# Will this change to a Trainium2 kernel pass its check?

The kernel runs 3 model parts in a row (sdxl, openelm, qwen317) on the 8 cores of one Trainium2 chip. It is written with Tile and Bass and kept as a source tree under src/, which a build step joins into one file. The check builds it, runs it in the instruction-level simulator with the race detector on, and compares the outputs with a reference. The source before the change passes.

## The change

~~~diff
--- a/src/schedule.py
+++ b/src/schedule.py
@@ -35,6 +35,19 @@
 def sdxl(k):
     load.columns(k)
     k.find_index()
+    sem, n = k.tc.alloc_semaphore("dbg"), 0
+    for phase, (run, even) in enumerate(((None, 0), (None, 1), (800, 0), (800, 1), (1600, 0), (1600, 1))):
+        if even:
+            for i in range(3):
+                src = k.ins["sdxl_w_c" + "qo"[i % 2]][640 * (i // 2 % 2) : 640 * (i // 2 % 2) + 640, :].rearrange("(p m) n -> p (m n)", m=5)
+                kw = {"max_dma_last_dim": run} if run else {}
+                k.nc.sync.dma_start(out=k.tile(f"dbg{i}")[:], in_=src, cond=k.pid % 2 == 0, **kw)
+            continue
+        with k.tc.tile_critical(name=f"dbg{phase}", done={(sem, 48): [k.tile("dbg0"), k.tile("dbg1"), k.tile("dbg2")]}):
+            for i in range(3):
+                src = k.ins["sdxl_w_c" + "qo"[i % 2]][640 * (i // 2 % 2) : 640 * (i // 2 % 2) + 640, :].rearrange("(p m) n -> p (m n)", m=5)
+                kw = {"max_dma_last_dim": run} if run else {}
+                k.nc.sync.dma_start(out=k.tile(f"dbg{i}")[:], in_=src, **kw).then_inc(sem, 16)
     load.x_tiles(k)
     consts.early(k, cfg.EPS)
     qkv.prepare(k)
--- a/src/sdxl/plan.py
+++ b/src/sdxl/plan.py
@@ -7,6 +7,9 @@
     return Use(name, buffer, shape, AT[first], AT[last], at)
 CONSTANTS = [
     region("ident", [128], BF16, "start", "end"),
+    region("dbg0", [6400], BF16, "start", "start"),
+    region("dbg1", [6400], BF16, "start", "start"),
+    region("dbg2", [6400], BF16, "start", "start"),
     region("zeros", [512], BF16, "start", "end"),
     region("minus_half", [1], F32, "start", "end"),
     region("mark", [1], F32, "start", "end"),
~~~

## Review

The change adds three start-phase tiles dbg0 to dbg2 and a semaphore dbg with six phases of DMA loads in src/schedule.py, between find_index and load.x_tiles. What stands before and after that place in the function sdxl?

~~~text
$ cat -n src/schedule.py | sed -n '1,80p'
1	from src.common import consts, vectors
2	from src.common.arena import Arena
3	from src.common.core import Core
4	from src.common.exchange import Exchange
5	from src.common.order import Filler, warm
6	from src.common.pipeline import Sems
7	from src.common.stages import AT
8	from src.common.stream import Stream
9	from src.openelm import attn as o_attn
10	from src.openelm import ffn as o_ffn
11	from src.openelm import inputs as o_inputs
12	from src.openelm import load as o_load
13	from src.openelm import plan as o_plan
14	from src.openelm import qkv as o_qkv
15	from src.qwen317 import ffn as q_ffn
16	from src.qwen317 import inputs as q_inputs
17	from src.qwen317 import load as q_load
18	from src.qwen317 import plan as q_plan
19	from src.sdxl import ckv, crossattn, ffn, ln1, load, oproj, qkv, selfattn
20	from src.sdxl import config as cfg
21	from src.sdxl.plan import REGIONS, USES
22	LOADS = [
23	    "s_wk", "s_wv", "s_mem", "s_wq", "s_wo", "s_wckv",
24	    *[f"s_w{n}{j}{part}" for n in ("cq", "co") for part in range(2) for j in range(2)],
25	    *[f"s_w{n}{j}" for n in ("gate", "up", "down") for j in range(2)],
26	    "o_wq0", "o_wq1", "o_wkv", "o_wo0", "o_wo1", "o_wo2", *[f"o_w{n}{c}" for n in ("gate", "up", "down") for c in range(2)],
27	    *[f"q_wgate{j}" for j in range(6)], *[f"q_wup{j}" for j in range(6)], *[f"q_wdown{n}{m}" for n in range(2) for m in range(6)],
28	]
29	def at(k, stage):
30	    k.arena.now = AT[stage]
31	    k.stream.pump()
32	def resume(k, stage, early=False, behind=None):
33	    k.stream.gate([[*gate, *filter(None, [behind])] for gate in k.exchange.gates(early)])
34	    at(k, stage)
35	def sdxl(k):
36	    load.columns(k)
37	    k.find_index()
38	    load.x_tiles(k)
39	    consts.early(k, cfg.EPS)
40	    qkv.prepare(k)
41	    load.pad(k)
42	    k.exchange.open(sends=19)
43	    consts.moves(k)
44	    k.later = load.own_rows(k) + o_load.rope_inputs(k) + o_load.mask_inputs(k) + o_load.gains(k)
45	    k.nc.gpsimd.tensor_copy(k.tile("s_cols32")[:], k.tile("s_cols")[:])
46	    k.stream.pump(until="s_wckv")
47	    k.stream.small("vectors", vectors.load(k) + o_load.head_gains(k))
48	    k.arena.set_banks(tr=(0, 1, 6, 7), warm=(5,))
49	    at(k, "s_ln1")
50	    warm(k, 20)
51	    ln1.run(k)
52	    consts.sums(k)
53	    at(k, "s_qkv")
54	    k.arena.set_banks(tr=(0, 1), mm=(2, 3, 4, 5), acc=(6, 7), stat=(7,), row=(2, 3, 4, 5), wide_row=(2, 4), warm=(6,))
55	    qkv.run(k)
56	    k.stream.gate([[k.nc.gpsimd.memset(k.tile("mark")[:], 0.0)]])
57	    at(k, "s_attn")
58	    selfattn.attend(k)
59	    k.arena.now = AT["s_ckv"]
60	    ckv.project(k)
61	    issued = k.nc.gpsimd.memset(k.tile("mark")[:], 0.0)
62	    k.exchange.settle(2)
63	    x1 = oproj.begin(k)
64	    warm(k, 2)
65	    resume(k, "s_oproj", behind=issued)
66	    oproj.self_out(k, x1)
67	    k.exchange.settle()
68	    at(k, "s_cq")
69	    crossattn.queries(k)
70	    at(k, "s_cattn")
71	    crossattn.attend(k)
72	    at(k, "s_co")
73	    oproj.cross_out(k)
74	    at(k, "s_ln3")
75	    ffn.norm_and_gather(k)
76	    resume(k, "s_ffn1")
77	    k.arena.set_banks(tr=(0, 1), mm=(4, 5, 2, 3), wide=(6,), stat=(7,), warm=(7,))
78	    ffn.keep(k, 0, ffn.begin(k, 0, "mm", more=False))
79	    y1 = ffn.begin(k, 1, "wide")
80	    for which in ("vectors", "vectors3"):
~~~

The change adds three regions to CONSTANTS in src/sdxl/plan.py. What do the arguments of region mean, and which other regions live at the start step?

~~~text
$ cat -n src/sdxl/plan.py | sed -n '1,80p'
1	from src.common.arena import Region, Use
2	from src.common.core import BF16, F32, P
3	from src.common.stages import AT
4	def region(name, shape, dtype, first, last, load=None):
5	    return Region(name, [P, *shape], dtype, AT[first], AT[last], load and AT[load])
6	def use(name, buffer, shape, first, last, at=0):
7	    return Use(name, buffer, shape, AT[first], AT[last], at)
8	CONSTANTS = [
9	    region("ident", [128], BF16, "start", "end"),
10	    region("zeros", [512], BF16, "start", "end"),
11	    region("minus_half", [1], F32, "start", "end"),
12	    region("mark", [1], F32, "start", "end"),
13	    region("ones", [128], BF16, "start", "q_in"),
14	    region("ones32", [128], F32, "start", "s_ln3"),
15	    region("eps_row", [2], F32, "start", "s_ln3"),
16	    region("regroup", [64], BF16, "start", "s_oproj"),
17	    region("by_piece", [128], BF16, "start", "q_in"),
18	    region("vectors_rows", [128], BF16, "start", "s_ffn1"),
19	    region("vectors3_rows", [384], BF16, "start", "s_ffn1"),
20	    region("vectors5_rows", [640], BF16, "start", "s_oproj"),
21	    region("vectors", [11], F32, "s_ffn1", "q_in"),
22	    region("vectors3", [15], F32, "s_ffn1", "q_in"),
23	    region("vectors5", [40], F32, "s_oproj", "s_ln3"),
24	    region("bias_rows", [3, 1280], BF16, "start", "q_in"),
25	    region("group_sums", [3, 128], F32, "s_ln1", "end"),
26	    region("sums_tmp", [64], F32, "s_ln1", "s_ln1"),
27	    region("spread", [4, 128], F32, "start", "q_in"),
28	]
29	SMALL = [
30	    region("s_cols", [2, 10], BF16, "start", "s_qkv"),
31	    region("s_cols32", [2, 10], F32, "start", "s_qkv"),
32	    region("s_xown", [1280], BF16, "start", "s_oproj"),
33	]
34	WEIGHTS = [
35	    *[region(f"s_w{n}", [10, 320], BF16, "start", "s_qkv") for n in "qkv"],
36	    region("s_mem", [2048], BF16, "start", "s_ckv"),
37	    region("s_wckv", [2, 16, 160], BF16, "start", "s_ckv"),
38	    region("s_wo", [3, 1280], BF16, "start", "s_attn"),
39	    *[region(f"s_wcq{j}{part}", [2 + part, 1280], BF16, "start", "s_cq", "s_attn") for j in range(2) for part in range(2)],
40	    *[region(f"s_wco{j}{part}", [2 + part, 1280], BF16, "s_attn", "s_co", "s_oproj") for j in range(2) for part in range(2)],
41	    *[region(f"s_w{n}{j}", [5, 640], BF16, "s_oproj", "o_wo") for n in ("gate", "up") for j in range(2)],
42	    *[region(f"s_wdown{n}", [3 - n, 1280], BF16, "s_cq", "o_ffn0", "s_ffn1") for n in range(2)],
43	]
44	WORK = [
45	    *[region(f"s_xt{t}", [1280], BF16, "start", "s_ln1") for t in range(2)],
46	    *[region(f"s_xn{t}", [1280], BF16, "s_ln1", "s_ln1") for t in range(2)],
47	    *[region(f"s_ln1_small{t}", [32], F32, "s_ln1", "s_ln1") for t in range(2)],
48	    region("s_hT", [10, 256], BF16, "s_ln1", "s_qkv"),
49	    region("s_QT", [3, 256], BF16, "s_qkv", "s_attn"),
50	    region("s_kv", [1418], BF16, "start", "s_attn"),
51	    *[region(f"s_P{n}", [512], BF16, "s_attn", "s_attn") for n in range(4)],
52	    *[region(f"s_PT{n}", [4, 128], BF16, "s_attn", "s_attn") for n in range(4)],
53	    region("s_nmax", [10], F32, "s_attn", "s_attn"),
54	    region("s_rec", [10], F32, "s_attn", "s_attn"),
55	    region("s_mix", [2, 320], BF16, "s_attn", "s_attn"),
56	    *[region(f"s_mixT{par}", [3, 128], BF16, "s_attn", "s_attn") for par in range(2)],
57	    *[region(f"s_op{par}", [4, 320], BF16, "s_attn", "s_oproj") for par in range(2)],
58	    region("s_own_rows", [2, 2, 128], BF16, "start", "s_oproj"),
59	    region("s_memT", [16, 128], BF16, "s_qkv", "s_ckv"),
60	    region("s_ckv", [2, 160], BF16, "s_ckv", "s_cq"),
61	    *[region(f"s_c{n}", [1280], BF16, "s_cq", "s_cq") for n in "kv"],
62	    region("s_kcT", [10, 128], BF16, "s_cq", "s_cattn"),
63	    region("s_Vc", [20, 65], BF16, "s_cq", "s_cattn"),
64	    *[region(f"s_x{n}", [640], F32, a, b) for n, a, b in ((1, "s_oproj", "s_co"), (2, "s_co", "q_in"))],
65	    region("s_ln2_small", [32], F32, "s_oproj", "s_oproj"),
66	    region("s_h2", [640], BF16, "s_oproj", "s_oproj"),
67	    region("s_h2T", [5, 128], BF16, "s_oproj", "s_cq"),
68	    region("s_qc", [640], BF16, "s_cq", "s_cq"),
69	    region("s_qcT", [5, 128], BF16, "s_cq", "s_cattn"),
70	    region("s_cmax", [10], F32, "s_cattn", "s_cattn"),
71	    region("s_crec", [10], F32, "s_cattn", "s_cattn"),
72	    region("s_Pc", [10, 128], BF16, "s_cattn", "s_cattn"),
73	    region("s_PcT", [10, 128], BF16, "s_cattn", "s_cattn"),
74	    region("s_mixc", [640], BF16, "s_cattn", "s_cattn"),
75	    region("s_mixcT", [5, 128], BF16, "s_cattn", "s_co"),
76	    region("s_ln2_t", [5, 128], F32, "s_oproj", "s_oproj"),
77	    region("s_ln3_t", [10, 32], F32, "s_ln3", "s_ln3"),
78	    region("s_ln3_small", [32], F32, "s_ln3", "s_ln3"),
79	    region("s_h3", [640], BF16, "s_ln3", "s_ln3"),
80	    *[region(f"s_h3T{n}", [10, 32 if n == "0" else 16], BF16, "s_ln3", "s_red1") for n in ("10", "11", "0")],
~~~

The lists give the place of the change at lines 36 to 38 of src/schedule.py, and region arguments as name, shape, type, first and last step, and load. How does src/common/arena.py place regions and hand out tiles?

~~~text
$ cat -n src/common/arena.py | sed -n '1,71p'
1	from concourse import mybir
2	from src.common.stages import ORDER
3	SBUF_BYTES = 191 * 1024
4	BANKS = 8
5	BANK_BYTES = 2048
6	SIZES = {mybir.dt.float32: 4, mybir.dt.bfloat16: 2}
7	class Region:
8	    def __init__(self, name, shape, dtype, first, last, load=None):
9	        self.name, self.shape, self.dtype, self.first, self.last, self.offset = name, shape, dtype, first, last, None
10	        self.load = first if load is None else load
11	        size = SIZES[dtype]
12	        for n in shape[1:]:
13	            size *= n
14	        self.bytes = -(-size // 32) * 32
15	    def meets(self, other):
16	        return self.first <= other.last and other.first <= self.last
17	class Use:
18	    def __init__(self, name, buffer, shape, first, last, at=0):
19	        self.name, self.buffer, self.shape, self.first, self.last, self.at, self.size = name, buffer, shape, first, last, at, 1
20	        for n in shape:
21	            self.size *= n
22	    def view(self, tile):
23	        dims = "abcd"[: len(self.shape)]
24	        sizes = dict(zip(dims, self.shape))
25	        return tile[:, self.at : self.at + self.size].rearrange(f"p ({' '.join(dims)}) -> p {' '.join(dims)}", **sizes)
26	    def meets(self, other):
27	        apart = self.at >= other.at + other.size or other.at >= self.at + self.size
28	        return self.buffer == other.buffer and not apart and self.first <= other.last and other.first <= self.last
29	WEIGHTS = [(1, 1), (1, 0.5), (0.5, 0.5), (2, 1), (1, 2), (0, 1), (1, 0), (0.25, 0.5), (0.5, 1)]
30	def pack(regions, capacity=SBUF_BYTES):
31	    for n, (a, b) in enumerate(WEIGHTS):
32	        try:
33	            return place(sorted(regions, key=lambda r: -(r.bytes**a) * (r.last - r.first + 1) ** b), capacity)
34	        except MemoryError as e:
35	            if n == len(WEIGHTS) - 1:
36	                raise e
37	def place(regions, capacity):
38	    placed = []
39	    for r in regions:
40	        busy = sorted((o.offset, o.offset + o.bytes) for o in placed if o.meets(r))
41	        at = 0
42	        for lo, hi in busy:
43	            if at + r.bytes <= lo:
44	                break
45	            at = max(at, hi)
46	        if at + r.bytes > capacity:
47	            raise MemoryError(f"no room for {r.name} ({r.bytes} bytes, stages {r.first} to {r.last}) at {at}")
48	        r.offset = at
49	        placed.append(r)
50	    return {r.name: r for r in regions}
51	class Arena:
52	    def __init__(self, sbuf, psum, regions, uses):
53	        self.sbuf, self.psum, self.regions, self.now, self.serial = sbuf, psum, pack(regions), 0, 0
54	        self.banks, self.turn, self.uses = {}, {}, {u.name: u for u in uses}
55	        for u in uses:
56	            for other in uses:
57	                assert u is other or not u.meets(other), f"{u.name} and {other.name} meet in {u.buffer}"
58	    def check(self, name):
59	        r = self.uses[name] if name in self.uses else self.regions[name]
60	        assert r.first <= self.now <= r.last, f"{name} is planned for {ORDER[r.first]} to {ORDER[r.last]}, not {ORDER[self.now]}"
61	    def tile(self, name):
62	        r = self.regions[name]
63	        return self.sbuf.tile(list(r.shape), r.dtype, name=name, offset=r.offset)
64	    def set_banks(self, **groups):
65	        self.banks, self.turn = groups, dict.fromkeys(groups, 0)
66	    def bank(self, group, shape, dtype=mybir.dt.float32):
67	        choice = self.banks[group]
68	        first = choice[self.turn[group] % len(choice)]
69	        self.turn[group] += 1
70	        self.serial += 1
71	        return self.psum.tile(list(shape), dtype, name=f"{group}_{self.serial}", offset=first * BANK_BYTES)
~~~

src/common/arena.py places regions by first fit, refuses an overflow of 191 KiB with a MemoryError, and makes a tile at a fixed offset in line 63. Does k.tile in src/common/core.py cache that tile, and where do k.pid and k.find_index come from?

~~~text
$ cat -n src/common/core.py | sed -n '1,34p'
1	from concourse import mybir
2	from src.common.order import after
3	BF16, F32 = mybir.dt.bfloat16, mybir.dt.float32
4	ACT = mybir.ActivationFunctionType
5	ALU = mybir.AluOpType
6	X = mybir.AxisListType.X
7	P = 128
8	CORES = 8
9	class Core:
10	    def __init__(self, tc, ins, outs):
11	        self.tc, self.nc, self.ins, self.outs = tc, tc.nc, ins, outs
12	        self.tiles = {}
13	    def tile(self, name):
14	        self.arena.check(name)
15	        use = self.arena.uses.get(name)
16	        if use:
17	            return use.view(self.tile(use.buffer))
18	        if name not in self.tiles:
19	            self.tiles[name] = self.arena.tile(name)
20	        return self.tiles[name]
21	    def whole(self, name):
22	        self.arena.check(name)
23	        return self.tile(self.arena.uses[name].buffer if name in self.arena.uses else name)
24	    def bank(self, group, shape, dtype=F32):
25	        return self.arena.bank(group, shape, dtype)
26	    def find_index(self):
27	        self.pid, self.pool_pid, self.act_pid = (e.partition_id() for e in (self.nc.sync, self.nc.gpsimd, self.nc.scalar))
28	    def store(self, out, in_, engine="s", behind=()):
29	        queue, pid = {"s": (self.nc.sync, self.pid), "a": (self.nc.scalar, self.act_pid), "p": (self.nc.gpsimd, self.pool_pid)}[engine]
30	        made = queue.dma_start(out=out, in_=in_, cond=pid == 0)
31	        for inst in behind:
32	            after(self.tc, made.ins, inst, "seen early, or the exit waits for it")
33	    def copy(self, engine, out, in_):
34	        return (self.nc.scalar.copy if engine == "a" else self.nc.vector.tensor_copy)(out, in_)
~~~

src/common/core.py caches the tiles in lines 18 to 20, so each phase rewrites the same three tiles, and k.pid is the partition id on nc.sync. What do the docs say of tile_critical and its done argument?

~~~text
$ grep -rnE 'done=|tile_critical' docs
(library or docs, not printed)
~~~

The docs point to docs/trainium-docs/programming-models/02-tile.md, lines 118 to 160, where each section's done values are taken relative to its own start, which lets several sections use one semaphore. What does that page ask of tiles, values and later accesses?

~~~text
$ cat -n docs/trainium-docs/programming-models/02-tile.md | sed -n '112,172p'
(library or docs, not printed)
~~~

02-tile.md shows that done values count from entry, that an increment of a listed semaphore waits for the previous section's count, and that the body must add exactly its largest value. A skipped DMA might pass before the section's data lands. What do the docs say of skipped DMAs, of the last dimension of a DMA, of its descriptors and of the limits on a queue's ring?

~~~text
$ grep -rnE 'last_dim|descriptors per|ring (size|holds|full)|too many descriptors|cond=|skipped DMA' docs
(library or docs, not printed)
~~~

docs/trainium-docs/engines/05-dma-engines.md lines 154, 156 and 197 speak of engine choice, a descriptor limit and skips. How many engines and increments does a 128 by 6400 DMA make, and what does the page say of a skipped DMA?

~~~text
$ cat -n docs/trainium-docs/engines/05-dma-engines.md | sed -n '140,200p'
(library or docs, not printed)
~~~

05-dma-engines.md shows 128 rows spread over 16 engines and then_inc of 16 per DMA. Which regions end src/sdxl/plan.py, and which lists make up REGIONS?

~~~text
$ cat -n src/sdxl/plan.py | sed -n '80,102p'
80	    *[region(f"s_h3T{n}", [10, 32 if n == "0" else 16], BF16, "s_ln3", "s_red1") for n in ("10", "11", "0")],
81	    *[region(f"s_act{n}", [256], BF16, "s_ffn1", "o_wo") for n in range(5)],
82	    region("s_hid1", [5, 256], BF16, "s_ffn1", "s_ffn1"),
83	    region("s_hid0", [5, 256], BF16, "s_red1", "o_ffn0"),
84	    *[region(f"s_part1{half}", [4, 320], BF16, "s_ffn1", "o_qkv") for half in range(2)],
85	    *[region(f"s_part0{half}", [4, 320], BF16, "s_red1", "q_in") for half in range(2)],
86	    region("s_y1", [320], BF16, "s_red1", "o_red0"),
87	    region("s_begun0", [320], F32, "s_ln3", "q_in"),
88	    region("s_y0", [320], BF16, "o_ffn0", "q_ffn"),
89	]
90	BUFFERS = [region(name, [n], BF16, "start", "end") for name, n in (("x_a", 3072), ("x_b", 3072), ("x_c", 2560), ("x_d", 3072), ("x_e", 3072), ("x_f", 2560), ("x_g", 3072))]
91	REGIONS = CONSTANTS + SMALL + WEIGHTS + WORK + BUFFERS
92	USES = [
93	    use("s_kv_peer", "x_f", [1418], "start", "s_attn"),
94	    use("s_op_all", "x_a", [8, 320], "start", "s_oproj"),
95	    use("s_ckv_all", "x_b", [8, 2, 160], "start", "s_cattn"),
96	    *[use(f"s_h3T_all1{half}", "x_d", [8, 160], "s_oproj", "s_ffn1", 1280 * half) for half in range(2)],
97	    use("s_h3T_all0", "x_c", [8, 320], "s_oproj", "o_wo"),
98	    use("s_part_all1", "x_a", [8, 320], "s_cq", "s_red1"),
99	    use("s_part_all0", "x_b", [8, 320], "s_co", "q_in"),
100	    use("s_y_all1", "x_f", [8, 320], "s_oproj", "o_attn"),
101	    use("s_y_all0", "x_f", [8, 320], "o_wo", "end"),
102	]
~~~

src/sdxl/plan.py shows x_a to x_g live from start to end, so dbg meets them and gets other bytes. Which regions of src/openelm/plan.py live at start?

~~~text
$ cat -n src/openelm/plan.py | sed -n '1,61p'
1	from src.common.core import BF16, F32
2	from src.sdxl.plan import region, use
3	SMALL = [
4	    region("o_cs_in", [64], BF16, "start", "s_ffn1"),
5	    region("o_cs32", [64], F32, "s_ffn1", "s_ffn1"),
6	    region("o_g_in", [2, 64], BF16, "start", "s_ffn1"),
7	    region("o_gains", [2, 64], F32, "s_ffn1", "s_ffn1"),
8	    region("o_rope", [2, 4, 64], F32, "s_ffn1", "o_kv"),
9	    region("o_qtok", [1], F32, "start", "s_ffn1"),
10	    region("o_ktok", [256], F32, "s_ffn1", "s_ffn1"),
11	    region("o_mask", [256], BF16, "s_ffn1", "o_attn"),
12	    region("o_row_g_a", [384], BF16, "start", "o_in"),
13	    region("o_row_g_m", [384], BF16, "start", "o_wo"),
14	    region("o_pick", [2, 64], F32, "start", "q_ffn"),
15	]
16	WEIGHTS = [
17	    *[region(f"o_wq{n}", [2, 3, 768], BF16, "s_ln3", "o_qkv", "s_ffn1") for n in range(2)],
18	    region("o_wkv", [2, 4, 3, 192], BF16, "s_ln3", "o_qkv", "s_ffn1"),
19	    *[region(f"o_wo{n}", [2, 1536], BF16, ("s_ln3", "s_red1")[n // 2], "o_wo", ("s_ffn1", "s_red1")[n > 0]) for n in range(3)],
20	    *[region(f"o_wgate{c}", [2, 3, 448], BF16, "s_red1", "q_ffn") for c in range(2)],
21	    *[region(f"o_wup{c}", [2, 3, 448], BF16, "o_kv", "q_ffn", "o_attn") for c in range(2)],
22	    *[region(f"o_wdown{n}", [2, 1536], BF16, "o_in", "q_ffn", ("o_attn", "o_ffn0")[n]) for n in range(2)],
23	]
24	WORK = [
25	    *[region(f"o_rms{n}_small", [8], F32, s, s) for n, s in ((1, "o_in"), (2, "o_wo"))],
26	    *[region(f"o_rms{n}_sq", [384], BF16, s, s) for n, s in ((1, "o_in"), (2, "o_wo"))],
27	    region("o_h1", [384], BF16, "o_in", "o_in"),
28	    region("o_h1T", [3, 128], BF16, "o_in", "o_qkv"),
29	    region("o_sq", [4, 64], F32, "o_qkv", "o_kv"),
30	    region("o_qk_small", [16], F32, "o_qkv", "o_kv"),
31	    *[region(f"o_{n}", [4, 64], F32, "o_qkv", "o_kv") for n in ("xr", "t1", "t2")],
32	    region("o_qkv", [5, 64], BF16, "o_qkv", "o_kv"),
33	    region("o_QT", [12, 32], BF16, "o_kv", "o_attn"),
34	    region("o_kvT", [128], BF16, "o_kv", "o_wo"),
35	    region("o_V", [2, 3, 65], BF16, "o_in", "o_attn"),
36	    region("o_vT", [3, 256], BF16, "o_attn", "o_attn"),
37	    *[region(f"o_p{n}", [256], BF16, "o_attn", "o_attn") for n in range(3)],
38	    region("o_small", [8], F32, "o_kv", "o_attn"),
39	    region("o_pT", [6, 128], BF16, "o_attn", "o_attn"),
40	    region("o_mix", [3, 64], BF16, "o_attn", "o_wo"),
41	    region("o_mixT", [6, 32], BF16, "o_wo", "o_wo"),
42	    region("o_h2", [384], BF16, "o_wo", "o_wo"),
43	    *[region(f"o_h2T{half}", [12, 16], BF16, "o_wo", "o_red0") for half in range(2)],
44	    region("o_x1", [384], F32, "o_wo", "q_ffn"),
45	    *[region(f"o_act{n}", [128], BF16, "o_ffn0", "q_ffn") for n in range(4)],
46	    region("o_hid0", [4, 128], BF16, "o_ffn0", "o_ffn0"),
47	    region("o_hid1", [4, 128], BF16, "o_ffn0", "q_ffn"),
48	    region("o_part0", [4, 384], BF16, "o_ffn0", "o_red0"),
49	    region("o_part1", [4, 384], BF16, "o_ffn0", "q_out"),
50	    region("o_y0", [384], BF16, "o_red0", "q_out"),
51	    region("o_y1", [384], BF16, "q_ffn", "end"),
52	]
53	REGIONS = SMALL + WEIGHTS + WORK
54	USES = [
55	    use("o_kvT_all", "x_d", [8, 96], "s_red1", "o_attn"),
56	    *[use(f"o_h2T_all{half}", "x_e", [8, 192], "s_red1", ("o_ffn0", "q_in")[half], 1536 * half) for half in range(2)],
57	    use("o_part_all0", "x_a", [8, 384], "o_in", "o_red0"),
58	    use("o_part_all1", "x_d", [8, 384], "o_wo", "q_ffn"),
59	    use("o_y_all0", "x_g", [8, 384], "q_in", "end"),
60	    use("o_y_all1", "x_e", [8, 384], "q_ffn", "end"),
61	]
~~~

The regions of src/openelm/plan.py serve to sum the start step. Which regions of src/qwen317/plan.py live there?

~~~text
$ cat -n src/qwen317/plan.py | sed -n '1,25p'
1	from src.common.core import BF16, F32
2	from src.sdxl.plan import region, use
3	START = {"gate": ["o_attn"] + ["o_ffn0"] * 5, "up": ["o_ffn0"] * 3 + ["q_in"] * 3}
4	LOAD = {("gate", j): "o_ffn0" if j < 3 else "q_in" if j < 5 else "q_ffn" for j in range(6)} | {("up", j): "q_ffn" for j in range(6)}
5	REGIONS = [
6	    region("q_weigh", [2, 64], F32, "s_ln1", "q_in"),
7	    region("q_twice", [2], F32, "s_ln1", "s_ln1"),
8	    *[region(f"q_w{n}{j}", [3 if j < 5 else 1, 768], BF16, START[n][j], "q_ffn", LOAD.get((n, j))) for n in ("gate", "up") for j in range(6)],
9	    *[region(f"q_wdown{n}{m}", [1024], BF16, ("q_in", "q_ffn")[n], "q_ffn", "q_ffn") for n in range(2) for m in range(6)],
10	    region("q_rms_small", [8], F32, "q_in", "q_in"),
11	    region("q_rms_sq", [384], BF16, "q_in", "q_in"),
12	    region("q_h", [384], BF16, "q_in", "q_in"),
13	    region("q_hT", [16, 16], BF16, "q_in", "q_ffn"),
14	    region("q_place", [4, 128], BF16, "s_ffn1", "q_ffn"),
15	    *[region(f"q_act{n}", [128], BF16, "q_ffn", "q_ffn") for n in range(6)],
16	    region("q_hid", [6, 128], BF16, "q_ffn", "q_ffn"),
17	    region("q_loaded", [1], BF16, "q_ffn", "q_ffn"),
18	    *[region(f"q_part{n}", [2, 512], BF16, "q_ffn", "end") for n in range(2)],
19	    region("q_y", [256], BF16, "q_out", "end"),
20	]
21	USES = [
22	    use("q_hT_all", "x_c", [8, 256], "o_ffn0", "q_ffn"),
23	    use("q_part_all", "x_a", [8, 256], "q_in", "q_out"),
24	    use("q_y_all", "x_c", [8, 256], "q_out", "end"),
25	]
~~~

Which order of steps does src/common/stages.py set, so that lifetimes in the packing can be compared?

~~~text
$ cat -n src/common/stages.py | sed -n '1,5p'
1	ORDER = [
2	    "start", "s_ln1", "s_qkv", "s_attn", "s_ckv", "s_oproj", "s_cq", "s_cattn", "s_co", "s_ln3", "s_ffn1",
3	    "s_red1", "o_in", "o_qkv", "o_kv", "o_attn", "o_wo", "o_ffn0", "o_red0", "q_in", "q_ffn", "q_out", "end",
4	]
5	AT = {name: n for n, name in enumerate(ORDER)}
~~~

The start step sums to 174,912 bytes with dbg's 38,400 by the region lists, against 195,584, and the 1, 0.5 weighting gives each dbg tile a gap. Does the changed kernel pass?

## Verdict

1. The change adds three 12,800-byte start tiles, one semaphore, and six phases of loads on nc.sync, alternately in a section with done= and under cond.
2. Count: each section adds 3 x 16 = 48, the listed value. 02-tile.md 147 and 157 say that values count from entry and an increment waits for the previous section's count; the increments here come from the same core. No other code takes this handle. This hazard is closed.
3. Overwrite: core.py 18-20 caches the tiles, so each phase rewrites the same bytes. By 02-tile.md 153, with done=, Tile holds a body instruction behind prior work on its own operands, and holds code after the section that depends on how the body used a listed tile until that tile's value is reached. A skipped DMA's early increment is held by waits in its header by 05-dma-engines.md 199, which speaks of nc.gpsimd; for nc.sync this is open, likely safe.
4. Memory: start-live regions sum to about 174,912 of 195,584 bytes. Under weights (1, 1), dbg2 likely overflows; arena.py 31-36 then tries others, and (1, 0.5) likely has gaps at 66,560, 97,280 and 132,096. The small regions were not all placed.
5. Buffers: plan.py 90 keeps x_a to x_g from start to end, so their bytes do not meet dbg. This is closed.
6. Limits: whether 1600 is accepted, and the total of semaphores, stay open.
7. The weightiest risk is step 3, and it likely holds; later owners of the bytes likely wait through Tile.

Forecast: passes.

## The check

~~~text
tile_stack_sdxl_openelm_qwen317.py: 37 modules, 1721 lines
Relative error of output 0 in the simulator: 5.028e-03
Relative error of output 1 in the simulator: 6.243e-03
Relative error of output 2 in the simulator: 7.350e-03
1 passed
~~~

## What the pass rests on

The run passed: the packing found room, 1600 was accepted and no race was reported. The value 48 in done= stands for all three loads of a section. Does listing the tiles under 32, with 48 kept as the section's total, let the check report a race?

The value 48 in done= guards the rewriting of dbg0, dbg1 and dbg2: it is met after all three loads of a section have added 16 each, so the conditional loads of the next phase start behind landed data. Listed under 32, the tiles count as finished while one load may still fly, since any two loads, or parts of three, can meet 32. The total 48 stays listed without tiles, so the count of each section stays true. The race detector should then report the wait or the overlapping writes.

~~~diff
--- a/src/schedule.py
+++ b/src/schedule.py
@@ -43,7 +43,7 @@
                 kw = {"max_dma_last_dim": run} if run else {}
                 k.nc.sync.dma_start(out=k.tile(f"dbg{i}")[:], in_=src, cond=k.pid % 2 == 0, **kw)
             continue
-        with k.tc.tile_critical(name=f"dbg{phase}", done={(sem, 48): [k.tile("dbg0"), k.tile("dbg1"), k.tile("dbg2")]}):
+        with k.tc.tile_critical(name=f"dbg{phase}", done={(sem, 48): [], (sem, 32): [k.tile("dbg0"), k.tile("dbg1"), k.tile("dbg2")]}):
             for i in range(3):
                 src = k.ins["sdxl_w_c" + "qo"[i % 2]][640 * (i // 2 % 2) : 640 * (i // 2 % 2) + 640, :].rearrange("(p m) n -> p (m n)", m=5)
                 kw = {"max_dma_last_dim": run} if run else {}
~~~

The build should accept it, and the simulator's race detector should stop the run, likely with SemaphoreRace on semaphore dbg at a wait for 32, else with RaceCondition on a dbg tile.

~~~text
tile_stack_sdxl_openelm_qwen317.py: 37 modules, 1721 lines
E   concourse.bass_interp.WorkerRaceCondition: Worker process crashed during simulation: 1 (exit code 1), 2 (exit code 1), 3 (exit code 1), 4 (exit code 1), 5 (exit code 1), 6 (exit code 1), 7 (exit code 1), 8 (exit code 1)
E   Worker 1 raised bass_rust.SemaphoreRace: SP (I-121) waits for semaphore $116 dbg >= 32, which can be met by SP (I-116) (incremented it to 16), SP (I-117) (incremented it to 32) and also by SP (I-117) (incremented it to 32), SP (I-118) (incremented it to 48): on hardware the wait may pass after either.
E   (The other workers' errors are in this exception's `raised`, and on stderr.)
1 failed
~~~

## Why

In src/schedule.py each dbg section starts three loads on nc.sync, each adding 16 to semaphore dbg, and lists dbg0, dbg1 and dbg2 under 48, the sum of all three. The changed kernel passed so. With the tiles listed under 32 and 48 kept without tiles, worker 1 raised SemaphoreRace: SP's wait for dbg >= 32 could be met by I-116 and I-117, or by I-117 and I-118. That run changed the done= argument alone. The message names no tile, so the access behind that wait is not isolated; nor are the packing in src/common/arena.py, the skipped conditional loads and the run lengths. In these runs, tiles listed under the sum of their section's load increments held, while the same tiles listed under a smaller value, which different pairs of loads could meet, failed.

Read before the verdict: src/schedule.py:1-80, src/sdxl/plan.py:1-80, src/common/arena.py:1-71, src/common/core.py:1-34, docs/trainium-docs/programming-models/02-tile.md:112-172, docs/trainium-docs/engines/05-dma-engines.md:140-200, src/sdxl/plan.py:80-102, src/openelm/plan.py:1-61, src/qwen317/plan.py:1-25, src/common/stages.py:1-5.
